# Will this change to a Trainium2 kernel pass its check?

The kernel runs 3 model parts in a row (tinyllama, hgrn, minicpm2) on the 8 cores of one Trainium2 chip. It is written with Tile and Bass and kept as a source tree under src/, which a build step joins into one file. The check builds it, runs it in the instruction-level simulator with the race detector on, and compares the outputs with a reference. The source before the change passes.

## The change

~~~diff
--- a/src/common/stream.py
+++ b/src/common/stream.py
@@ -1,6 +1,6 @@
 from concourse import mybir
 from src.common.ctx import BF16
-RING = 3
+RING = 6
 class Load:
     def __init__(self, name, first, last, pieces, aside=False):
         self.name, self.first, self.last, self.pieces, self.aside = name, first, last, pieces, aside
--- a/src/hgrn/plan.py
+++ b/src/hgrn/plan.py
@@ -10,9 +10,9 @@
     ("z", 256, "gatesA", "mix", 6), ("z_fullA", 2048, "upA", "proj2"), ("z_halfA", 2304, "upA", "proj2"),
     ("z_fullB", 2048, "upA", "proj2"), ("z_halfB", 2304, "upA", "proj2"), ("z_fullT", 384, "upA", "tail"), ("z_halfT", 448, "upA", "tail"),
     ("z_fullD", 1664, "upA", "mix"), ("z_halfD", 1888, "upA", "mix"),
-    ("xn2", 1024, "proj2", "up3", 4), ("xg2", 512, "proj2", "mix", 4), ("xg2_allA", 4096, "upA", "tail"), ("xg2_allB", 4096, "upA", "scores"),
+    ("xn2", 1024, "gatesA", "up3", 4), ("xg2", 512, "gatesA", "mix", 4), ("xg2_allA", 4096, "upA", "tail"), ("xg2_allB", 4096, "upA", "scores"),
     ("xg2_allT", 768, "upA", "tail"), ("xg2_allD", 3328, "qkv3", "proj3"),
-    ("row4", 512, "proj2", "proj3", 4), ("hid2", 1024, "proj2", "up3", 4),
+    ("row4", 512, "gatesB", "proj3", 4), ("hid2", 1024, "gatesB", "up3", 4),
     ("part2", 4096, "tail", "up3", 3), ("part2T", 768, "tail", "up3"),
     ("recv2A", 4096, "upA", "up3"), ("recv2T", 768, "upA", "qkv3"), ("recv2B", 4096, "qkv3", "up3"), ("recv2D", 3328, "qkv3", "up3"),
     ("y1", 1536, "proj2", "fin3"), ("landing", 4096, "qkv3", "fin3"), ("x3", 100, "proj2", "up3"), ("x3_all", 832, "upA", "qkv3"),
@@ -29,7 +29,7 @@
     Load("wg2", "proj", "gatesB", by_ktiles(KT, 640, 2, lambda ins: [(0, ins["hgrn_w_f"]), (256, ins["hgrn_w_u"]), (448, ins["hgrn_w_y"])])),
     Load("wp2", "proj", "mix", rows_192("hgrn_w_o_own")),
     Load("wgu2", "downB", "proj3", _gate_up),
-    Load("wd2", "gatesB", "up3", by_ktiles(4, 1536, 1, lambda ins: [(0, ins["hgrn_w_mdown"])])),
+    Load("wd2", "downB", "up3", by_ktiles(4, 1536, 1, lambda ins: [(0, ins["hgrn_w_mdown"])])),
 ]
 def join_ends(cx):
     for t in cx.stream.arrived["wg2"]:
--- a/src/minicpm2/plan.py
+++ b/src/minicpm2/plan.py
@@ -27,7 +27,7 @@
     return [(t[:], ins["minicpm2_w_down"].rearrange("(k p) n -> p k n", p=120))]
 LOADS = [
     Load("k_past", "downB", "proj2", _past("minicpm2_k_past")),
-    Load("wq3", "gatesB", "qkv3", by_ktiles(KT, 320, 4, lambda ins: [(at, ins["minicpm2_w_" + x]) for at, x in ((0, "q"), (192, "k"), (256, "v"))])),
+    Load("wq3", "tail", "qkv3", by_ktiles(KT, 320, 4, lambda ins: [(at, ins["minicpm2_w_" + x]) for at, x in ((0, "q"), (192, "k"), (256, "v"))])),
     Load("v_past", "tail", "mix", _past("minicpm2_v_past")),
     Load("wp3", "tail", "proj3", rows_192("minicpm2_w_o_own")),
     Load("wgu3", "qkv3", "up3", by_ktiles(KT, 960, 1, lambda ins: [(0, ins["minicpm2_w_gate"]), (480, ins["minicpm2_w_up"])])),
--- a/src/schedule.py
+++ b/src/schedule.py
@@ -14,10 +14,10 @@
 GROUPS = (
     ("mixA", "mixB", "xg1A", "xg1 sums A", "mixC", "xg1B", "xg1 sums B", "xg1C", "xg1 sums C"),
     (
-        "part1A", "y0gA", "y0g sums A", "part1B", "part1C", "y0gB", "y0g sums B", "zA", "y0gC", "y0g sums C", "zB", "zT",
-        "xg2A", "xg2 sums A", "xg2T", "xg2 sums T", "xg2B", "xg2 sums B", "zD", "part2T", "part2A", "x3",
+        "part1A", "y0gA", "y0g sums A", "part1B", "part1C", "y0gB", "y0g sums B", "zA", "y0gC", "y0g sums C", "xg2A",
+        "xg2 sums A", "zB", "zT", "xg2T", "xg2 sums T", "xg2B", "xg2 sums B", "zD", "part2T", "part2A", "x3",
     ),
-    ("y0", "xg2D", "xg2 sums D", "m", "part2B", "x4", "part2D", "y1AB", "y2", "y1C"),
+    ("xg2D", "xg2 sums D", "m", "y0", "x4", "part2B", "part2D", "y2", "y1AB", "y1C"),
 )
 UP, DOWN = (6, 0, 1, 2), (3, 4, 5)
 ORDERED = {getattr(mybir.EngineType, e) for e in ("PE", "Activation", "DVE", "Pool", "SP")}
@@ -35,15 +35,17 @@
         with tc.manual_schedule(engines=ORDERED):
             start(cx)
             tinyllama(cx)
-            minicpm2(cx, *hgrn(cx))
+            minicpm2(cx, hgrn(cx))
             cx.exchange.finish()
 def start(cx):
     consts.warm(cx)
     consts.identity(cx, "ident", BF16)
     consts.identity(cx, "ident32", F32)
     inputs.load(cx)
-    cx.stream.feed("vec_rows", "wo1", "x_own", "own_rows", "bias_o")
-    cx.stream.feed("wgu1", count=5)
+    cx.stream.feed("vec_rows", "wo1")
+    cx.stream.feed("wgu1", count=4)
+    cx.stream.feed("x_own", "own_rows", "bias_o")
+    cx.stream.feed("wgu1", count=3)
     cx.exchange = Exchange(cx, [[(name, EXCHANGES[name]) for name in group] for group in GROUPS])
 def tinyllama(cx):
     consts.build(cx)
@@ -55,7 +57,7 @@
     gates.prepare(cx)
     a, b, c = (project1.run(cx, chunk, n) for n, chunk in enumerate(ALL))
     cx.stream.hold(some(a, 1))
-    cx.stream.feed("wgu1", count=3)
+    cx.stream.feed("wgu1", count=2)
     go(a, woven)
     some(b, 3)
     up, scale = mlp1.up_by_rows(cx, A, (3, 4, 5)), mlp1.row(cx, A)
@@ -64,26 +66,26 @@
     go(b)
     some(up, 6)
     some(scale, 1)
-    some(c, 3)
+    some(up, 3)
     go(scale)
+    scale = mlp1.row(cx, B)
     some(up, 2)
-    go(c)
-    scale = mlp1.row(cx, B)
-    some(up, 3)
     some(scale, 1)
     some(up, 2)
     go(scale, up)
     up, scale = mlp1.up(cx, B, UP), mlp1.row(cx, C)
     some(up, 1)
+    some(c, 3)
+    some(up, 1)
+    go(c, up)
     some(scale, 1)
-    some(up, 1)
-    go(scale, up, mlp1.down(cx, A, DOWN))
+    go(mlp1.down(cx, A, DOWN), scale)
     up, summed = mlp1.up(cx, C, UP), finish1.reduce(cx, A, 3)
     some(up, 2)
     cx.stream.hold(some(up, 1))
     go(summed)
 def hgrn(cx):
-    cx.stream.feed("k_past", "wgu2")
+    cx.stream.feed("k_past", "wgu2", "wd2")
     p2.join_ends(cx)
     go(mlp1.down(cx, B, DOWN), mlp1.down(cx, C, DOWN))
     gated, summed, turning = gates.run(cx, A, (6, 0, 1, 2, 4)), finish1.reduce(cx, B, 5), cache.turn(cx, (3, 5))
@@ -92,56 +94,46 @@
     go(gated, summed)
     some(turning, 2)
     go(scan.run(cx, A, [A]), finish1.reduce(cx, C, 3))
-    some(turning, 8)
-    gated = gates.run(cx, B, (6, 0, 1, 2, 4))
-    cx.stream.hold(some(gated, 1))
-    cx.stream.feed("wd2", "wq3")
-    go(gated)
-    a, b = project2.run(cx, A, A, 3), project2.run(cx, B, B, 4)
-    gated = gates.run(cx, C, (5, 6, 0, 1, 2))
-    some(a, 1)
-    some(gated, 1)
-    go(scan.run(cx, B, [B]), gated)
-    sent = scan.run(cx, C, [TAIL, BODY])
+    some(turning, 5)
+    a = project2.run(cx, A, A, 3)
+    some(a, 2)
+    go(gates.run(cx, B, (6, 0, 1, 2, 4)), a, scan.run(cx, B, [B]), gates.run(cx, C, (5, 6, 0, 1, 2)))
+    up, sent = mlp2.up(cx, A, (4, 2), early=1), scan.run(cx, C, [TAIL, BODY])
+    some(up, 1)
     some(sent, 1)
-    go(a)
+    scale = mlp2.row(cx, A)
+    some(scale, 1)
     qkv3.prepare(cx)
-    go(turning)
-    some(b, 1)
-    go(project2.run(cx, TAIL, C, 6), b, sent)
-    scale, up = mlp2.row(cx, A), mlp2.up(cx, A, (0, 1), early=1)
+    go(turning, scale, project2.run(cx, TAIL, C, 6), project2.run(cx, B, B, 5), up, sent)
+    few, down, scale = mlp2.few(cx, TAIL, (0, 1)), mlp2.down(cx, A, (2, 3, 4)), mlp2.row(cx, B)
+    cx.stream.hold(some(few, 1))
+    cx.stream.feed("wq3", "v_past", "wp3")
+    go(few, down)
     some(scale, 1)
+    go(finish2.reduce(cx, TAIL, TAIL, 5), scale)
+    up = mlp2.up(cx, B, (0, 1))
     some(up, 1)
-    go(scale, up)
-    few, down = mlp2.few(cx, TAIL, (2, 3)), mlp2.down(cx, A, (4, 5, 6))
-    cx.stream.hold(some(few, 1))
-    cx.stream.feed("v_past", "wp3")
-    go(few, down, finish2.reduce(cx, TAIL, TAIL, 2))
-    scale, up, stored = mlp2.row(cx, B, False), mlp2.up(cx, B, (0, 1)), finish1.store(cx, 5)
-    go(scale)
-    some(up, 1)
-    some(stored, 1)
-    return up, stored
-def minicpm2(cx, b, stored):
+    return up
+def minicpm2(cx, b):
     asking, scored, mixed = qkv3.run(cx), scores.run(cx), mix.run(cx)
     cx.stream.hold(some(asking, 1))
     cx.stream.feed("wgu3")
     go(project2.run(cx, BODY, C, 6), asking)
     some(scored, 1)
     cx.stream.feed("wd3")
-    go(b, scored, mixed, stored)
-    scale, d = mlp2.row(cx, BODY, False), mlp2.up(cx, BODY, (4, 5))
-    go(mlp2.down(cx, B, (4, 5, 6)), finish2.reduce(cx, A, A, 1), scale)
-    some(d, 1)
-    go(project3.run(cx), d, mlp2.down(cx, BODY, (4, 5, 6)), finish2.reduce(cx, B, B, 2))
-    raised, stored = mlp3.up(cx), finish2.store(cx, (A, B), 3)
+    go(b, scored, mixed)
+    scale, d, stored = mlp2.row(cx, BODY), mlp2.up(cx, BODY, (4, 5)), finish1.store(cx, 3)
+    go(scale, d)
+    some(stored, 1)
+    go(project3.run(cx), mlp2.down(cx, B, (4, 5, 6)), mlp2.down(cx, BODY, (4, 5, 6)), stored)
+    raised = mlp3.up(cx)
     some(raised, 12)
-    some(stored, 1)
-    go(raised, mlp3.down(cx))
+    go(finish2.reduce(cx, A, A, 1), raised, finish2.reduce(cx, B, B, 2), mlp3.down(cx))
     last = finish3.run(cx)
     some(last, 1)
-    go(finish2.reduce(cx, BODY, BODY, 3), stored)
-    stored = finish2.store(cx, (C,), 2)
-    some(stored, 1)
-    go(last, stored)
+    ab, d = finish2.store(cx, (A, B), 3), finish2.store(cx, (C,), 4)
+    some(ab, 1)
+    go(finish2.reduce(cx, BODY, BODY, 2))
+    some(d, 1)
+    go(last, ab, d)
 
--- a/src/tinyllama/plan.py
+++ b/src/tinyllama/plan.py
@@ -7,7 +7,7 @@
     ("gain32", 64, "in", "attn"), ("wide", 1536, "in", "attn"), ("table", 1536, "in", "attn"), ("wkv", 4096, "in", "attn"),
     ("raw", 768, "in", "attn", 2), ("both", 1536, "in", "attn", 2), ("turned", 2304, "in", "attn"), ("v", 1152, "in", "attn"),
     ("p", 1536, "in", "attn", 4), ("pT", 1536, "in", "attn", 4),
-    ("mixT", 512, "in", "upB", 3), ("mix_all", 4096, "in", "proj", 3),
+    ("mixT", 512, "in", "upB", 3), ("mix_all", 4096, "in", "upB", 3),
     ("xn1", 1024, "proj", "gatesA", 3), ("xg1", 512, "proj", "gatesA", 3),
     ("xg1_allA", 4096, "in", "upA"), ("xg1_allB", 4096, "in", "upB"), ("xg1_allC", 4096, "in", "upC"),
     ("row2", 512, "upA", "upC", 3), ("hid1A", 1536, "upA", "downA"), ("hid1B", 1536, "upB", "downB"), ("hid1C", 1536, "upC", "downB"),
@@ -41,11 +41,11 @@
 LOADS = [
     Load("gain1", "in", "attn", [([128, KT], _gain)]),
     Load("angles", "in", "attn", [([128, 2, TT, 32], _angles)]),
-    Load("x_own", "in", "proj", [([128, TT, 256], _own)]),
+    Load("x_own", "in", "upB", [([128, TT, 256], _own)]),
     Load("x1", "in", "attn", [([128, 2048], _x_piece(tile)) for tile in range(TT)]),
     Load("raw_kv", "in", "attn", [([128, 2, KT, 64], _kv_piece)]),
     Load("wq", "in", "attn", [([128, 4, 256], _p_major("tinyllama_w_q", 4)(k)) for k in range(0, KT, 4)]),
-    Load("wo1", "in", "proj", by_ktiles(KT, 256, 4, lambda ins: [(0, ins["tinyllama_w_o"])])),
+    Load("wo1", "in", "upB", by_ktiles(KT, 256, 4, lambda ins: [(0, ins["tinyllama_w_o"])])),
     Load("wgu1", "in", "upC", by_ktiles(KT, 2 * HIDDEN + 64, 1, lambda ins: [(0, ins["tinyllama_w_gate"]), (HIDDEN + 64, ins["tinyllama_w_up"])])),
     Load("wd1", "proj", "downB", _down + [([128, 1, 2048], _down_last, _pad)]),
 ]
~~~

## Review

The diff raises RING from 3 to 6 in src/common/stream.py and moves the lifetimes of several loads. From that hunk: what does RING bound, and how do feed and hold order the transfers?

~~~text
$ cat -n src/common/stream.py | sed -n '1,75p'
1	from concourse import mybir
2	from src.common.ctx import BF16
3	RING = 3
4	class Load:
5	    def __init__(self, name, first, last, pieces, aside=False):
6	        self.name, self.first, self.last, self.pieces, self.aside = name, first, last, pieces, aside
7	    def buffers(self):
8	        out = []
9	        for i, (shape, *_) in enumerate(self.pieces):
10	            size = 2
11	            for n in shape[1:]:
12	                size *= n
13	            out.append((f"{self.name}.{i}", size, self.first, self.last))
14	        return out
15	class Stream:
16	    def __init__(self, cx, loads):
17	        self.cx, self.turn, self.gate = cx, 0, None
18	        self.loads = {load.name: load for load in loads}
19	        self.arrived = {load.name: [] for load in loads}
20	        self.ring = [cx.tc.alloc_semaphore(f"weights{i}") for i in range(RING)]
21	    def feed(self, *names, count=None):
22	        for name in names:
23	            todo = self.loads[name].pieces[len(self.arrived[name]) :]
24	            for shape, fill, *prepare in todo[:count]:
25	                self._start(name, shape, fill, *prepare)
26	    def hold(self, instruction):
27	        self.gate = instruction
28	    def _start(self, name, shape, fill, prepare=None):
29	        cx, aside = self.cx, self.loads[name].aside
30	        if aside:
31	            semaphore, queue = cx.tc.alloc_semaphore(f"aside {name}{len(self.arrived[name])}"), cx.nc.scalar
32	        else:
33	            semaphore, queue = self.ring[self.turn % RING], cx.nc.sync
34	            self.turn += 1
35	        tile = cx.tile(f"{name}.{len(self.arrived[name])}", shape, BF16)
36	        parts = fill(cx.ins, tile)
37	        if prepare is not None:
38	            prepare(cx.nc, tile)
39	        with cx.tc.tile_critical(name="load", done={(semaphore, 16 * len(parts)): [tile]}):
40	            section = cx.tc.active_crit_inst
41	            for dst, src in parts:
42	                queue.dma_start(out=dst, in_=src).then_inc(semaphore, 16)
43	        if self.gate is not None and not aside:
44	            how = mybir.DependencyInfo(mybir.DependencyClass.Sync, mybir.DependencyReason.DATA)
45	            cx.tc.add_manual_dep(section, self.gate.ins.name, how, reason="weights held for an exchange")
46	            self.gate = None
47	        self.arrived[name].append(tile)
48	    def ktile(self, name, k, *more):
49	        for tile in [tile for load in (name, *more) for tile in self.arrived[load]]:
50	            if k < tile.shape[1]:
51	                return tile[:, k, :]
52	            k -= tile.shape[1]
53	        raise IndexError((name, k))
54	def by_ktiles(count, columns, chunk, parts):
55	    def piece(k, n):
56	        def fill(ins, t):
57	            out = []
58	            for at, src in parts(ins):
59	                src = src.rearrange("(kt p) n -> p kt n", p=128)[:, k : k + n]
60	                out.append((t[:, :, at : at + src.shape[2]], src))
61	            return out
62	        return [128, n, columns], fill
63	    return [piece(k, min(chunk, count - k)) for k in range(0, count, chunk)]
~~~

Each piece of a load that is not aside takes the next of RING semaphores (lines 33-34), a gate is added as a dependency of the next such piece and then cleared (43-46), and wait counts are left to tile_critical. From cx.tile at line 35 and the phase names in the diff: which code places tiles by lifetime, and which lines of src/ allocate semaphores?

~~~text
$ grep -rnE 'alloc_semaphore|PHASES|def tile\b|Arena|arena|BUFFERS|add_manual_dep|join_ends|\.arrived|"upB"|"upC"' src
src/minicpm2/plan.py:5:BUFFERS = [
src/minicpm2/plan.py:25:    return cx.stream.arrived[name][b // STEP][:, b % STEP, k * 64 : k * 64 + 64]
src/schedule.py:2:from src.common import arena, consts, matmul, vectors
src/schedule.py:12:BUFFERS = consts.BUFFERS + p1.BUFFERS + p2.BUFFERS + p3.BUFFERS + [b for load in LOADS for b in load.buffers()]
src/schedule.py:25:    places = arena.solve(BUFFERS)
src/schedule.py:26:    with tc.tile_pool(name="arena", bufs=1) as sbuf, tc.psum_pool(name="banks", bufs=1) as psum:
src/schedule.py:87:    p2.join_ends(cx)
src/common/ctx.py:11:    def tile(self, name, shape, dtype, chunk=""):
src/common/stream.py:19:        self.arrived = {load.name: [] for load in loads}
src/common/stream.py:20:        self.ring = [cx.tc.alloc_semaphore(f"weights{i}") for i in range(RING)]
src/common/stream.py:23:            todo = self.loads[name].pieces[len(self.arrived[name]) :]
src/common/stream.py:31:            semaphore, queue = cx.tc.alloc_semaphore(f"aside {name}{len(self.arrived[name])}"), cx.nc.scalar
src/common/stream.py:35:        tile = cx.tile(f"{name}.{len(self.arrived[name])}", shape, BF16)
src/common/stream.py:45:            cx.tc.add_manual_dep(section, self.gate.ins.name, how, reason="weights held for an exchange")
src/common/stream.py:47:        self.arrived[name].append(tile)
src/common/stream.py:49:        for tile in [tile for load in (name, *more) for tile in self.arrived[load]]:
src/common/consts.py:4:BUFFERS = [
src/common/vectors.py:30:        t = cx.stream.arrived[name][0]
src/common/exchange.py:51:        cx.tc.add_manual_dep(gate.ins, instruction.ins.name, how, reason="one exchange after the other")
src/common/timeline.py:4:    "upA", "upB", "downA", "upC",
src/common/pipeline.py:25:        cx.live[name] = cx.tc.alloc_semaphore(name.replace(" ", "_"))
src/tinyllama/inputs.py:12:    nc.vector.tensor_copy(wide[:], cx.stream.arrived["angles"][0][:].rearrange("p i t e -> p (i t) e").unsqueeze(2).to_broadcast([128, 2 * TT, 4, 32]))
src/tinyllama/inputs.py:17:    raw, wkv = cx.stream.arrived["raw_kv"][0], cx.tile("wkv", [128, KT, 128], BF16)
src/tinyllama/inputs.py:21:    nc, x = cx.nc, cx.stream.arrived["x1"][t]
src/tinyllama/inputs.py:26:    nc, x, inverse = cx.nc, cx.stream.arrived["x1"][t], cx[f"inverse{t}"]
src/tinyllama/inputs.py:29:    columns = cx.stream.arrived["x1"][t][:].rearrange("p (c kt) -> p kt c", kt=KT)
src/tinyllama/inputs.py:37:    nc, tokens, gain = cx.nc, slice(t * 128, t * 128 + 128), cx.stream.arrived["gain1"][0]
src/tinyllama/mlp.py:52:    used = [hid, *cx.stream.arrived["wd1"]]
src/tinyllama/project.py:5:    nc, mix, own, n = cx.nc, cx["mix_all" + chunk.name], cx.stream.arrived["x_own"][0], chunk.n
src/tinyllama/plan.py:5:BUFFERS = [
src/tinyllama/plan.py:10:    ("mixT", 512, "in", "upB", 3), ("mix_all", 4096, "in", "proj", 3),
src/tinyllama/plan.py:12:    ("xg1_allA", 4096, "in", "upA"), ("xg1_allB", 4096, "in", "upB"), ("xg1_allC", 4096, "in", "upC"),
src/tinyllama/plan.py:13:    ("row2", 512, "upA", "upC", 3), ("hid1A", 1536, "upA", "downA"), ("hid1B", 1536, "upB", "downB"), ("hid1C", 1536, "upC", "downB"),
src/tinyllama/plan.py:14:    ("part1", 4096, "downA", "gatesB", 3), ("recv1A", 4096, "upA", "upC"), ("recv1B", 4096, "upA", "gatesA"), ("recv1C", 4096, "upA", "gatesA"),
src/tinyllama/plan.py:15:    ("y0", 512, "upC", "qkv3", 3), ("y0g", 512, "upC", "tail", 3),
src/tinyllama/plan.py:49:    Load("wgu1", "in", "upC", by_ktiles(KT, 2 * HIDDEN + 64, 1, lambda ins: [(0, ins["tinyllama_w_gate"]), (HIDDEN + 64, ins["tinyllama_w_up"])])),
src/tinyllama/plan.py:53:    t = cx.stream.arrived["wgu1"][k]
src/build.py:3:The modules import each other as usual, by full path: "from src.common.arena import place", "from src.common import arena".
src/hgrn/mlp.py:30:    used = [hid, *cx.stream.arrived["wd2"]]
src/hgrn/project.py:11:        nc.tensor.matmul(ps[:, m], lhsT=cx.stream.arrived["bias_o"][0][:, m * 128 : m * 128 + 128], rhs=cx["ones_row"][:, :n], start=False, stop=False)
(43 lines in all)
~~~

The list shows calls of alloc_semaphore at stream.py lines 20 and 31 and at pipeline.py line 25, and placement is arena.solve, called at schedule.py line 25 on declared phases. The list also shows y0 ending at "qkv3" while the diff moves finish1.store. How does arena place buffers, and what does it do with tiles whose phases end?

~~~text
$ cat -n src/common/arena.py | sed -n '1,70p'
1	import random
2	from src.common.timeline import STAGE
3	LIMIT = 207 * 1024
4	ALIGN = 32
5	TRIES = 4000
6	def solve(buffers):
7	    rows = []
8	    for name, size, first, last, *slots in buffers:
9	        step, slots = -(-size // ALIGN) * ALIGN, slots[0] if slots else 1
10	        rows.append((step * slots, name, STAGE[first], STAGE[last], step, slots))
11	    assert len({r[1] for r in rows}) == len(rows), "two buffers share a name"
12	    tops = []
13	    for seed in range(TRIES):
14	        shuffle = random.Random(seed)
15	        weight = {r[1]: r[0] * (r[3] - r[2] + 2) * shuffle.uniform(0.4, 1.0) for r in rows}
16	        places, top = _place(sorted(rows, key=lambda r: (-weight[r[1]], r[1])))
17	        if top <= LIMIT:
18	            return places
19	        tops.append(top)
20	    raise AssertionError(f"no room: {min(tops)}; needed by stage {_needed(rows)}")
21	def _place(rows):
22	    placed, places = [], {}
23	    for total, name, first, last, step, slots in rows:
24	        at = 0
25	        for low, high in sorted((o, o + t) for o, t, f, l in placed if f <= last and first <= l):
26	            if at + total <= low:
27	                break
28	            at = max(at, high)
29	        placed.append((at, total, first, last))
30	        places[name] = (at, step, slots)
31	    return places, max(o + t for o, t, _, _ in placed)
32	def _needed(rows):
33	    return {stage: sum(r[0] for r in rows if r[2] <= n <= r[3]) for stage, n in STAGE.items()}
~~~

The grep on phases printed line 15 of src/tinyllama/plan.py with y0 from "upC" to "qkv3" and y0g to "tail", and finish1.store stands in the schedule hunk. What do reduce and store in src/tinyllama/finish.py write and read, and in which step of each generator?

~~~text
$ cat -n src/tinyllama/finish.py | sed -n '1,60p'
1	from src.common import residual
2	from src.common.chunks import ALL
3	from src.common.ctx import ACT, BF16
4	def reduce(cx, chunk, bank):
5	    nc, n = cx.nc, chunk.n
6	    y = cx.tile("y0", [128, 2, n], BF16, chunk.name)
7	    residual.reduce_received(cx, cx["recv1" + chunk.name], cx["xn1" + chunk.name][:], y[:], (bank,))
8	    residual.gather(cx, chunk, residual.with_gain(cx, chunk, y[:], "hgrn_g_a", "y0g"), "y0g")
9	    sq = cx.tile("sq", [128, 2, n], BF16, "y0g" + chunk.name)
10	    nc.scalar.activation(out=sq[:], in_=y[:], func=ACT.Square)
11	    yield
12	    residual.send_sums(cx, chunk, "y0g")
13	    yield
14	def store(cx, bank):
15	    yield from residual.store(cx, "y0", [cx["y0" + chunk.name] for chunk in ALL], cx.outs[0], 8, (bank,))
~~~

Arena lets two buffers share bytes when their declared stage ranges do not overlap (lines 25-28), and store reads y0 of every chunk in ALL and yields from residual.store (finish.py 14-15). From cx.tile and tile_pool at schedule.py line 26: does ctx.py place tiles so that Tile tracks shared bytes?

~~~text
$ cat -n src/common/ctx.py | sed -n '1,50p'
1	from concourse import mybir
2	BF16, F32, I32 = mybir.dt.bfloat16, mybir.dt.float32, mybir.dt.int32
3	ALU, ACT = mybir.AluOpType, mybir.ActivationFunctionType
4	BANK = 2048
5	class Ctx:
6	    def __init__(self, tc, ins, outs, sbuf, psum, places):
7	        self.tc, self.nc, self.ins, self.outs = tc, tc.nc, ins, outs
8	        self.sbuf, self.psum, self.places = sbuf, psum, places
9	        self.live, self.turns = {}, {}
10	        self.pid = self.nc.sync.partition_id()
11	    def tile(self, name, shape, dtype, chunk=""):
12	        place = name + chunk if name + chunk in self.places else name
13	        offset, step, slots = self.places[place]
14	        turn = self.turns.get(place, 0)
15	        self.turns[place] = turn + 1
16	        size = 2 if dtype == BF16 else 4
17	        for n in shape[1:]:
18	            size *= n
19	        assert size <= step, f"{name}: {size} bytes in a buffer of {step}"
20	        t = self.sbuf.tile(list(shape), dtype, offset=offset + (turn % slots) * step, name=f"{name}{turn}")
21	        self.live[name + chunk] = t
22	        return t
23	    def __getitem__(self, name):
24	        return self.live[name]
25	    def bank(self, shape, dtype, ring):
26	        turn = self.turns.get(ring, 0)
27	        self.turns[ring] = turn + 1
28	        return self.psum.tile(list(shape), dtype, offset=ring[turn % len(ring)] * BANK, name=f"bank{ring[turn % len(ring)]}")
~~~

ctx.py line 20 passes an explicit offset to sbuf.tile, so sharing of bytes is seen by Tile. If store reads y0 after another buffer placed on the same bytes is allocated, the outcome depends on the library: which lines in lib/concourse treat an allocation over a live tile, a later read of the displaced tile, or its release?

~~~text
$ grep -rnE 'overlap|[Rr]eleased tile|use.after|is_released|stale|overwritten|already released|evict' lib/concourse
(library or docs, not printed)
~~~

Those library lines did not show what Tile does when a displaced tile is read later. Hazards now named: y0 read by store after its last stage; other plan lifetimes cut or stretched in the diff; group order of y0, m, x4 and part2B; the ring of six. Which buffers, in stage order, start near the moved store and may lie on y0's bytes?

~~~text
$ grep -rnE '"(qkv3|scores|mix|proj3|up3|fin3)"|STAGE|"y0"|finish1\.store' src
src/minicpm2/plan.py:6:    ("kT3", PAIRS * 642 * 2, "gatesA", "scores"),
src/minicpm2/plan.py:7:    ("h3", KT * 24 * 2, "qkv3", "qkv3"), ("flat3", 1280, "qkv3", "qkv3"), ("angles3", 128, "proj2", "qkv3"),
src/minicpm2/plan.py:8:    ("rot3", 1024, "qkv3", "qkv3", 3), ("turned3", 512, "qkv3", "qkv3"), ("new_v", 128, "proj2", "mix"),
src/minicpm2/plan.py:9:    ("qz", 1880, "proj2", "scores"), ("own3", 48, "proj2", "mix"), ("spread3", 48, "mix", "mix"),
src/minicpm2/plan.py:10:    ("p3", 1284, "scores", "mix"), ("pT3", 720, "mix", "mix"), ("p_new", 144, "proj2", "mix"),
src/minicpm2/plan.py:11:    ("m4", 768, "mix", "mix"), ("mA", 48, "mix", "fin3"), ("mB", 48, "mix", "fin3"),
src/minicpm2/plan.py:12:    ("m_full", 384, "qkv3", "proj3"), ("m_half", 448, "qkv3", "proj3"),
src/minicpm2/plan.py:13:    ("xn3", 192, "proj3", "proj3"), ("sq3", 96, "proj3", "proj3"), ("x4", 100, "proj2", "fin3"), ("x4_all", 832, "qkv3", "fin3"),
src/minicpm2/plan.py:14:    ("h4", KT * 24 * 2, "up3", "up3"), ("side3", 960, "up3", "up3"), ("hid3", 960, "up3", "up3"), ("hidT3", 192, "up3", "up3"),
src/minicpm2/plan.py:15:    ("part3", 768, "up3", "fin3"), ("y2", 768, "fin3", "fin3"), ("recv3", 6144, "qkv3", "fin3"),
src/minicpm2/plan.py:30:    Load("wq3", "gatesB", "qkv3", by_ktiles(KT, 320, 4, lambda ins: [(at, ins["minicpm2_w_" + x]) for at, x in ((0, "q"), (192, "k"), (256, "v"))])),
src/minicpm2/plan.py:31:    Load("v_past", "tail", "mix", _past("minicpm2_v_past")),
src/minicpm2/plan.py:32:    Load("wp3", "tail", "proj3", rows_192("minicpm2_w_o_own")),
src/minicpm2/plan.py:33:    Load("wgu3", "qkv3", "up3", by_ktiles(KT, 960, 1, lambda ins: [(0, ins["minicpm2_w_gate"]), (480, ins["minicpm2_w_up"])])),
src/minicpm2/plan.py:34:    Load("wd3", "scores", "up3", [([120, 4, 1536], _down)]),
src/schedule.py:20:    ("y0", "xg2D", "xg2 sums D", "m", "part2B", "x4", "part2D", "y1AB", "y2", "y1C"),
src/schedule.py:120:    scale, up, stored = mlp2.row(cx, B, False), mlp2.up(cx, B, (0, 1)), finish1.store(cx, 5)
src/common/arena.py:2:from src.common.timeline import STAGE
src/common/arena.py:10:        rows.append((step * slots, name, STAGE[first], STAGE[last], step, slots))
src/common/arena.py:33:    return {stage: sum(r[0] for r in rows if r[2] <= n <= r[3]) for stage, n in STAGE.items()}
src/common/consts.py:16:    ("sums", 512, "proj", "proj3", 4),
src/common/consts.py:17:    ("sums_all", 512, FIRST, "proj3", 10),
src/common/consts.py:18:    ("pre", 2048, "upA", "proj3", 2),
src/common/consts.py:19:    ("side", 512, "upA", "proj3", 2),
src/common/consts.py:20:    ("lift", 256, "upA", "proj3", 2),
src/common/consts.py:21:    ("sq", 512, "proj", "qkv3", 3),
src/common/vectors.py:25:    Load("bias_o", "in", "mix", [([1, 256], lambda ins, t: [(t[:], ins["hgrn_b_o_own"].unsqueeze(0))])]),
src/common/timeline.py:10:    "qkv3", "scores", "mix", "proj3",
src/common/timeline.py:11:    "up3", "fin3",
src/common/timeline.py:13:STAGE = {name: n for n, name in enumerate(NAMES)}
src/tinyllama/plan.py:15:    ("y0", 512, "upC", "qkv3", 3), ("y0g", 512, "upC", "tail", 3),
src/tinyllama/plan.py:58:        "mix": [("mix_all", c.name, every, BF16)],
src/tinyllama/plan.py:66:EXCHANGES["y0"] = [("dram", "y0", [8, 128, 768], BF16)]
src/tinyllama/finish.py:6:    y = cx.tile("y0", [128, 2, n], BF16, chunk.name)
src/tinyllama/finish.py:15:    yield from residual.store(cx, "y0", [cx["y0" + chunk.name] for chunk in ALL], cx.outs[0], 8, (bank,))
src/tinyllama/attention.py:122:        cx.exchange.send("mix" + chunk.name, [(cx["mix_all" + chunk.name][:], mixT[:].rearrange("p m t -> p (m t)"), ROWS)])
src/hgrn/gates.py:4:COLUMNS = {"f0": 0, "u0": 256, "f1u1": 128, "y0": 448, "y1": 512}
src/hgrn/gates.py:25:    glu.silu_scaled(cx, ps["y0"][:], row[:], sides[0][:])
src/hgrn/project.py:7:    y = cx["y0" + whole.name][:, :, within(chunk, whole)]
src/hgrn/plan.py:6:    ("half_bias", 8, "in", "gatesB"), ("ones_row", 256, "in", "mix"),
(51 lines in all)
~~~

Line 10 of src/minicpm2/plan.py starts p3 (1284 bytes) at "scores" and pT3 at "mix", both after y0 ends at "qkv3"; no printed line gives offsets, so sharing is likely and not shown. From sbuf.tile(offset=...) in ctx.py: which documented rules say when a tile at an explicit offset is released and how a later use of it fails?

~~~text
$ grep -rnE 'offset=|release|deadlock|same bytes|same slot|old tile|earlier tile' docs
(library or docs, not printed)
~~~

The search pointed to docs/trainium-docs/programming-models/02-tile.md lines 48 to 65: hand-placed tiles may overlap, Tile adds waits for a first write, and the compile fails where a single instruction reads from one tile and writes to another that shares its bytes. What do these lines say of an older tile that is still read after a newer tile on its bytes was written?

~~~text
$ cat -n docs/trainium-docs/programming-models/02-tile.md | sed -n '46,66p'
(library or docs, not printed)
~~~

Line 48 says a first write waits for the last use of earlier tiles on its bytes, so a store issued after p3 could wait on itself through engine order if they share bytes. From residual.store at finish.py line 15: which engine and step read y0?

~~~text
$ grep -rnE '^def store|^def (some|go)\b|"(p3|pT3|m4|wgu3)"|p3\[|tiles?\[|for .* in tiles|yield|exchange\.send|identity|transpose\(' src/common/residual.py
19:    cx.exchange.send(name + chunk.name, [(every[:], sent[:].rearrange("p m t -> p (m t)"), ROWS)])
27:    cx.exchange.send(f"{name} sums {chunk.name}", [(cx["sums_all" + name + chunk.name][:], sums[:], "R p f -> S (R p) f")])
28:def store(cx, name, cols, out, owners, ring):
34:            nc.tensor.transpose(ps[:, m * 128 : m * 128 + 128], part[:, m], cx["ident"][:])
39:        cx.exchange.send_to_rank0(name, every[:, :, :], lambda r: [every[r]], [sent])
44:        cx.exchange.send_to_rank0(name, every[:], lambda r: [every[:, r]], [sent])
47:    yield
52:    yield
~~~

In residual.py the transposes of the given columns stand at line 34, before the first yield at line 47, so nc.tensor reads y0 in the first step of the store. From p3, pT3 and wd3 in src/minicpm2/plan.py: which lines write p3 and pT3, and which nc.tensor lines use them?

~~~text
$ grep -rnE '"p3"|"pT3"|"m4"|"spread3"|\bp\[|pT\[|nc\.tensor|^def |yield|new_v|exchange' src/minicpm2/mix.py
5:def run(cx):
6:    nc, p, new_v = cx.nc, cx["p3"], cx["new_v"]
9:        transpose.to_bank(cx, ps[:, k, :], [(0, p[:, k * 128 : k * 128 + 128])])
10:    spread = cx.tile("spread3", [ROWS, SEQS], BF16)
11:    nc.vector.tensor_tensor(out=spread[:], in0=cx["own3"][:], in1=p[:, 640:641].to_broadcast([ROWS, SEQS]), op=ALU.mult)
14:    pT, p_new = cx.tile("pT3", [128, BLOCKS, ROWS], BF16), cx["p_new"]
15:    nc.vector.tensor_copy(pT[:], ps[:])
17:    yield
24:                weights, values = (pT[:, k], past(cx, "v_past", b, k)) if k < BLOCKS else (p_new, new_v[:])
25:                nc.tensor.matmul(out[32 * i : 32 * i + 3, q, :], lhsT=weights[:, 3 * b : 3 * b + 3], rhs=values, start=k == 0, stop=k == BLOCKS)
26:    yield
28:def _send(cx, out):
30:    m4 = cx.tile("m4", [128, 6, 64], BF16)
39:    cx.exchange.send_192("m", cx["m_full"], cx["m_half"], mA[:], mB[:])
~~~

mix.py fetches p3, passes it to transpose.to_bank at line 9, writes pT3 at 15 and sends m at 39; it did not print the write of p3. From exchange.py line 51 in the earlier list: how does the group order of m, y0, x4 and part2B gate a send, and would a send out of order be refused or wait?

~~~text
$ cat -n src/common/exchange.py | sed -n '1,70p'
1	from concourse import mybir
2	from concourse.replica_groups import get_cc_xor_peer_info
3	from src.common.ctx import F32
4	GROUPS = [list(range(8))]
5	ARMS = 256
6	FROM_ALL = "recv3"
7	DRAM = "dram"
8	SLOTS = 64
9	LOOSE = 6
10	ROWS = "R p f -> S p R f"
11	class Exchange:
12	    def __init__(self, cx, groups):
13	        self.cx, self.groups, self.at, self.todo, self.unread = cx, groups, -1, [], {}
14	        self._open_next()
15	    def _open_next(self):
16	        self.at += 1
17	        if self.at == len(self.groups):
18	            return
19	        cx, group = self.cx, self.groups[self.at]
20	        self.todo = [name for name, _ in group]
21	        self._settle()
22	        landing = [self._landing(*tile) for _, tiles in group for tile in tiles]
23	        slots = SLOTS if self.at == 0 else 2 * len(group)
24	        self.opening = cx.tc.collective(replica_groups=GROUPS, shared_outs=landing, sems=slots, stream=f"group{self.at % 2}")
25	        self.cc = self.opening.__enter__()
26	        self.free = list(self.cc.sems)
27	    def _landing(self, buffer, chunk, shape, dtype):
28	        cx = self.cx
29	        if buffer != DRAM:
30	            tile = cx.tile(buffer, shape, dtype, chunk)
31	            if buffer == FROM_ALL:
32	                cx.nc.gpsimd.memset(tile[:], 0.0)
33	            return tile[:]
34	        cx.live[DRAM + chunk] = cx.nc.dram_tensor(f"landing_{chunk}", list(shape), dtype)
35	        return cx[DRAM + chunk][:, :, :]
36	    def _sent(self, name):
37	        assert self.todo.pop(0) == name, name
38	        if not self.todo:
39	            self.opening.__exit__(None, None, None)
40	            self._open_next()
41	    def _settle(self, loose=LOOSE):
42	        for key in list(self.unread)[: max(len(self.unread) - loose, 0)]:
43	            cc, slot, count, sources = self.unread.pop(key)
44	            cc.wait_inc(slot, count, acquire_for_writing=sources, block_collective=True)
45	    def finish(self):
46	        self._settle(0)
47	    def hold(self, instruction):
48	        cx = self.cx
49	        gate = cx.nc.gpsimd.memset(cx.tile("tiny", [1, 1], F32)[:], 0.0)
50	        how = mybir.DependencyInfo(mybir.DependencyClass.Sync, mybir.DependencyReason.DATA)
51	        cx.tc.add_manual_dep(gate.ins, instruction.ins.name, how, reason="one exchange after the other")
52	    def send(self, name, parts, form="repeat"):
53	        assert self.todo[0] == name, (self.todo, name)
54	        self._settle()
55	        cc, arrived, read = self.cc, self.free.pop(), self.free.pop()
56	        total = 0
57	        for dst, src, pattern in parts:
58	            total += cc.remote_dma_broadcast_einops(dst, src, remote_sem=arrived, local_sem=read, **{form: pattern})
59	        cc.wait_inc(arrived, total, acquire=[dst for dst, _, _ in parts])
60	        count = len(parts) * self.cx.nc.gpsimd.remote_dma_broadcast_local_sem_inc
61	        self.unread[name] = (cc, read, count, [src for _, src, _ in parts])
62	        self._sent(name)
63	    def send_192(self, name, full, half, sent_full, sent_half):
64	        self.send(name, [(full, sent_full, ROWS), (half[0:64, 1:9], sent_half, ROWS), (half[64:128, 0:8], sent_half, ROWS)])
65	    def send_words(self, name, dst, src):
66	        self.send(name, [(dst[:].bitcast(F32), src[:].bitcast(F32), ROWS)])
67	    def send_to_rank0(self, name, dst, slot, src):
68	        assert self.todo[0] == name, (self.todo, name)
69	        cx, cc, arrived = self.cx, self.cc, self.free.pop()
70	        for arm in cx.tc.SwitchCoreId([mybir.EngineType.Pool], n=ARMS):
~~~

exchange.py lines 37 and 53 assert the group order and stop the build on a mismatch; they do not print the steps of x4 and part2B, so that order stays open. Line 68 asserts it for the store too. Does the check confirm that the late y0 readers form a cycle with a later tile on y0's bytes, which no printed offset shows?

## Verdict

1. RING goes from 3 to 6. stream.py lines 33 and 39 spread the loads over more semaphores, so fewer loads share a count; likely harmless.
2. The store of y0 moves: before, its first step ran in hgrn, ahead of scores and mix; now finish1.store starts after go(b, scored, mixed) and go(scale, d).
3. That store reads y0 of all chunks (finish.py 14-15) with transposes at residual.py line 34, before its first yield at 47. Line 15 of src/tinyllama/plan.py still ends y0 at "qkv3"; the diff does not extend it.
4. arena.py line 25 lets buffers of later stages take y0's 3 x 512 = 1536 bytes. p3 (1284 bytes) starts at "scores", pT3 and m4 at "mix", wd3 at "scores".
5. 02-tile.md line 48: a first write waits for the last use of earlier tiles on its bytes. If p3 lies there, its write waits for y0's transposes. mix.py line 9 consumes p3 ahead of them, likely on the same tensor engine, which runs in order: a cycle.
6. The solved offsets were not printed, so the overlap is likely, not shown; it weighs most.
7. Group order: a mismatch would trip exchange.py line 37, 53 or 68 (refused). The order of x4 and part2B was not read; open, weighed lower. The other altered lifetimes are also open.

Forecast: deadlock.

## The check

~~~text
tile_stack_tinyllama_hgrn_minicpm2.py: 42 modules, 1564 lines
E   concourse.bass_interp.DeadlockException: Deadlock detected!
E   Tile p30_3803 (needed by I-3807, InstActivation from src/common/softmax.py:14) is waiting for a slot of tag 'offset=172448 bytes=1312 bufs=1 align_bytes=32' of pool 'arena' (bufs=1); live tiles on the bytes of that tag's free slots: y00_1900, y01_2368, y02_2507.
E   If tiles on the same bytes must be live at the same time, give one of them other bytes, for example with offset= or a larger ring window.
Core 0 deadlocked waiting for tile slot p30_3803 (space=SB, bytes=167936, tag=Some("offset=172448 bytes=1312 bufs=1 align_bytes=32_arena_95")) in I-3807
(cores stuck: [0]; every core's waits and its program are in check.log)
1 failed
~~~

## Finding the cause

The run shows that p3 at src/common/softmax.py line 14 waits for bytes held by y00, y01 and y02, so the overlap is real. From residual.py line 34: does the store read y0 beyond its first step, and which other tiles does it allocate whose lifetime the moved store may exceed?

~~~text
$ cat -n src/common/residual.py | sed -n '1,55p'
1	from concourse import mybir
2	from src.common import vectors
3	from src.common.ctx import ACT, ALU, BF16, F32
4	from src.common.exchange import DRAM, ROWS
5	def reduce_received(cx, received, residual, out, ring):
6	    nc, n = cx.nc, received.shape[2]
7	    ps = cx.bank([128, n], F32, ring)
8	    for r in range(8):
9	        nc.tensor.matmul(ps[:], lhsT=cx["ident"][:], rhs=received[:, r, :], start=r == 0, stop=r == 7)
10	    nc.vector.tensor_tensor(out=out, in0=ps[:].rearrange("p (m t) -> p m t", m=2), in1=residual, op=ALU.add)
11	def with_gain(cx, chunk, x, gain, name):
12	    n = chunk.n
13	    sent = cx.tile(name, [128, 2, n], BF16)
14	    g = vectors.columns(cx, gain, 2).unsqueeze(2).to_broadcast([128, 2, n])
15	    cx.nc.vector.tensor_tensor(out=sent[:], in0=x, in1=g, op=ALU.mult)
16	    return sent
17	def gather(cx, chunk, sent, name):
18	    every = cx[name + "_all" + chunk.name]
19	    cx.exchange.send(name + chunk.name, [(every[:], sent[:].rearrange("p m t -> p (m t)"), ROWS)])
20	def send_sums(cx, chunk, name):
21	    nc, n, sq = cx.nc, chunk.n, cx["sq" + name + chunk.name]
22	    ps = cx.bank([1, n], F32, (7,))
23	    for m in range(2):
24	        nc.tensor.matmul(ps[:], lhsT=cx["ones"][:], rhs=sq[:, m, :], start=m == 0, stop=m == 1)
25	    sums = cx.tile("sums", [1, n], F32)
26	    nc.vector.tensor_copy(sums[:], ps[:])
27	    cx.exchange.send(f"{name} sums {chunk.name}", [(cx["sums_all" + name + chunk.name][:], sums[:], "R p f -> S (R p) f")])
28	def store(cx, name, cols, out, owners, ring):
29	    nc, groups = cx.nc, len(cols)
30	    own = cx.tile("y_own", [128, groups, 256], BF16)
31	    for g, part in enumerate(cols):
32	        ps = cx.bank([128, 256], BF16, ring)
33	        for m in range(2):
34	            nc.tensor.transpose(ps[:, m * 128 : m * 128 + 128], part[:, m], cx["ident"][:])
35	        nc.scalar.copy(own[:, g, :], ps[:])
36	    sent = own[:].rearrange("p g c -> p (g c)")
37	    if DRAM + name in cx.live:
38	        every = cx[DRAM + name]
39	        cx.exchange.send_to_rank0(name, every[:, :, :], lambda r: [every[r]], [sent])
40	        out = out.rearrange("(g p) (r c) -> g r p c", p=128, r=owners)
41	        src = [every[:owners, :, g * 256 : g * 256 + 256] for g in range(groups)]
42	    else:
43	        every = cx["landing" + name]
44	        cx.exchange.send_to_rank0(name, every[:], lambda r: [every[:, r]], [sent])
45	        out = out.rearrange("(g p) (r c) -> g p r c", p=128, r=owners)
46	        src = [every[:, :owners, g * 256 : g * 256 + 256] for g in range(groups)]
47	    yield
48	    for arm in cx.tc.SwitchCoreId([mybir.EngineType.SP], n=128):
49	        if arm.logical % 8 == 0:
50	            for g in range(groups):
51	                nc.sync.dma_start(out=out[g], in_=src[g])
52	    yield
~~~

The store reads y0 at line 34 before its yield and allocates y_own at line 30; afterwards lines 39 to 51 use the copy and the landing. Since p3 is allocated between the moved store's y0 and its use: what lifetime is declared for y_own, and which buffers begin at "proj3", the stage after the store's first step?

~~~text
$ grep -rnE 'y_own|"[a-zA-Z0-9_]+", [^,]+, "(proj3|mix)", "|Load\("[a-zA-Z0-9_]+", "(proj3|mix)"' src
src/minicpm2/plan.py:9:    ("qz", 1880, "proj2", "scores"), ("own3", 48, "proj2", "mix"), ("spread3", 48, "mix", "mix"),
src/minicpm2/plan.py:10:    ("p3", 1284, "scores", "mix"), ("pT3", 720, "mix", "mix"), ("p_new", 144, "proj2", "mix"),
src/minicpm2/plan.py:11:    ("m4", 768, "mix", "mix"), ("mA", 48, "mix", "fin3"), ("mB", 48, "mix", "fin3"),
src/minicpm2/plan.py:13:    ("xn3", 192, "proj3", "proj3"), ("sq3", 96, "proj3", "proj3"), ("x4", 100, "proj2", "fin3"), ("x4_all", 832, "qkv3", "fin3"),
src/common/consts.py:22:    ("y_own", 1536, "proj2", LAST, 2),
src/common/timeline.py:10:    "qkv3", "scores", "mix", "proj3",
src/common/residual.py:30:    own = cx.tile("y_own", [128, groups, 256], BF16)
~~~

consts.py line 22 keeps y_own from "proj2" to LAST with 2 slots, so it outlives the moved store; among the printed buffers xn3 and sq3 begin at "proj3". With y0 as the tile whose declared end is too early, does extending its lifetime over the moved store remove the cycle and still leave room in the arena?

Tile p30, first written at softmax.py line 14, waits for bytes held by y00, y01 and y02. Line 15 of src/tinyllama/plan.py ends y0 at "qkv3", and p3 begins at "scores" (src/minicpm2/plan.py line 10), so arena.py line 25 may let both lie on the same bytes; the run placed p3 at offset 172448 on them. The change to src/schedule.py starts finish1.store only after go(b, scored, mixed) and go(scale, d). Its transposes at residual.py line 34 are therefore the last readers of y0 and come after the softmax and mix. p3 waits for those readers, which stand behind the users of p3 in issue order: a cycle. Before, the first step of the store ran in hgrn, ahead of p3.

~~~diff
--- a/src/tinyllama/plan.py
+++ b/src/tinyllama/plan.py
@@ -12,7 +12,7 @@
     ("xg1_allA", 4096, "in", "upA"), ("xg1_allB", 4096, "in", "upB"), ("xg1_allC", 4096, "in", "upC"),
     ("row2", 512, "upA", "upC", 3), ("hid1A", 1536, "upA", "downA"), ("hid1B", 1536, "upB", "downB"), ("hid1C", 1536, "upC", "downB"),
     ("part1", 4096, "downA", "gatesB", 3), ("recv1A", 4096, "upA", "upC"), ("recv1B", 4096, "upA", "gatesA"), ("recv1C", 4096, "upA", "gatesA"),
-    ("y0", 512, "upC", "qkv3", 3), ("y0g", 512, "upC", "tail", 3),
+    ("y0", 512, "upC", "proj3", 3), ("y0g", 512, "upC", "tail", 3),
     ("y0g_allA", 4096, "upA", "gatesA"), ("y0g_allB", 4096, "upA", "gatesB"), ("y0g_allC", 4096, "upA", "gatesB"),
 ]
 def _p_major(name, chunk):
~~~

The arena likely still finds a placement with y0 kept through "proj3", p3 gets bytes outside y0, the scheduler no longer stops at p30, and the check likely passes. The remaining risk is a missing placement or another late reader whose lifetime was not read.

~~~text
tile_stack_tinyllama_hgrn_minicpm2.py: 42 modules, 1564 lines
Relative error of output 0 in the simulator: 5.338e-03
Relative error of output 1 in the simulator: 7.062e-03
Relative error of output 2 in the simulator: 7.231e-03
1 passed
~~~

## Why

The change to src/schedule.py put the first step of finish1.store behind scores and mix, while src/tinyllama/plan.py line 15 still ended y0 at "qkv3". p3 begins at "scores", so src/common/arena.py line 25 could give it y0's bytes. Tile's scheduler stopped the build: p30, needed at softmax.py line 14, waited for bytes on which y00, y01 and y02 were live. The transposes at residual.py line 34, still to read them, were written behind mix, which reads p3 at mix.py line 9: a cycle. With y0 ending at "proj3" and the store still late, the check passed; the new end also enters the whole placement, and no run changed the store's place alone.

In these runs, the build failed with p3 on y0's bytes and the store's first step after mix, and held with that step before scores or with y0 declared through "proj3".

Read before the verdict: src/common/stream.py:1-75, src/common/arena.py:1-70, src/tinyllama/finish.py:1-60, src/common/ctx.py:1-50, docs/trainium-docs/programming-models/02-tile.md:46-66, src/common/exchange.py:1-70.
